# Will this change to a Trainium2 kernel pass its check?

The kernel runs 4 model parts in a row (eva02, gmlpl, whispd, pythia410) on the 8 cores of one Trainium2 chip. It is written with Tile and Bass and kept as a source tree under src/, which a build step joins into one file. The check builds it, runs it in the instruction-level simulator with the race detector on, and compares the outputs with a reference. The source before the change passes.

## The change

~~~diff
--- a/src/common/columns.py
+++ b/src/common/columns.py
@@ -11,6 +11,7 @@
         self.cols = zone.take(f"{prefix}_cols", [128, n], F32)
         self.n, self.bank, self.vectors = n, bank, vectors
         self.scaled = None
+        self.copies = []
     def clear(self, env):
         env.nc.vector.memset(self.rows[:], 0.0)
     def loads(self):
@@ -41,6 +42,10 @@
                 block = self.block(*self.scaled[:2])
                 wait(env.nc.scalar, u)
                 u = s.act(env.nc.scalar.mul(block, block, self.scaled[2]))
+            for tensor, dst, name, n in self.copies:
+                wait(env.nc.scalar, u)
+                u = s.act(env.nc.scalar.copy(dst, self.block(name, n)[:self.widths[name]]))
+                s.keep(u, tensor)
             s.keep(t, ident, self.rows)
             s.keep(u, self.cols)
             return u
--- a/src/eva02/ffn.py
+++ b/src/eva02/ffn.py
@@ -41,8 +41,8 @@
     def statistics(self, i, hid):
         w, s = self.w, self.s
         wait(self.env.nc.vector, hid)
-        st = s.dve(self.env.nc.vector.bn_stats(out=w.hst[:, i, :], in_=w.hid[:, i, :]))
-        s.keep(st, w.hid, w.hst)
+        st = s.dve(self.env.nc.vector.bn_stats(out=w.hst[0][:, i, :], in_=w.hid[:, i, :]))
+        s.keep(st, w.hid, w.hst[0])
         return st
     def multiply(self, i, silu):
         return self.statistics(i, self.product(i, silu))
--- a/src/eva02/own.py
+++ b/src/eva02/own.py
@@ -24,7 +24,7 @@
         wait(nc.scalar, w.ln.read[h])
         copied = s.act(nc.scalar.copy(w.x1[:, ps.cols(h)], ps[h]))
     if pipe:
-        env.fill.put(s, 2, (7, 4))
+        env.fill.put(s, 3, (7, 4))
         pipe.exponential(pipe.round + 1)
         pipe.ahead = True
     done = row_apply_parts(env, s, w.ln, w.xn, w.x1, [t, copied])
@@ -55,22 +55,17 @@
         s.dve(nc.vector.tensor_tensor(out=w.pick[:, b, :n], in0=pick(k, len(slots), i), in1=spread, op=Alu.mult))
     t = s.used[bank] = s.dve(nc.vector.tensor_copy(w.lin[:, rows], lin))
     s.keep(t, w.pick, w.lin, k.ident, k.picks[16][0], *env.arena.homes([bank]))
-def gain_and_bias(env, s, p, k, banks, free):
-    nc, a = env.nc, env.arena
-    wait(nc.vector, free)
-    for i, name in enumerate(("g_hid", "b_hid")):
-        u = s.dve(nc.vector.tensor_copy(p.gbcol[:, :, i], p.cols2.block(name, c.FFK)[:c.FFW, :]))
-    s.keep(u, p.cols2.cols)
-    wait(nc.tensor, u, free, *[s.used.get(bank) for bank in banks])
-    for h, bank in enumerate(banks):
-        for j in range(c.FFK):
-            mm = nc.tensor.matmul(a.bank(bank, 512, 2), lhsT=p.gbcol[:, j, :], rhs=p.wdown[:, j, h * 512:(h + 1) * 512], start=j == 0, stop=j == c.FFK - 1)
-        t = s.pe(mm)
-        wait(nc.scalar, t)
-        u = s.used[bank] = s.act(nc.scalar.copy(p.gbrow[:, h * 512:(h + 1) * 512], a.bank(bank, 512, 2)))
-        s.keep(u, *a.homes([bank]))
+def gain_and_bias(env, p, h, s, bank):
+    nc, cols, ps = env.nc, slice(h * 512, h * 512 + 512), env.arena.bank(bank, 512, 2)
+    for j in range(c.FFK):
+        mm = nc.tensor.matmul(ps, lhsT=p.gbcol[:, j, :], rhs=p.wdown[:, j, cols], start=j == 0, stop=j == c.FFK - 1)
+    t = s.pe(mm)
+    yield
+    wait(nc.scalar, t)
+    u = s.act(nc.scalar.copy(p.gbrow[:, cols], ps))
     s.keep(t, p.gbcol, p.wdown)
     s.keep(u, p.gbrow)
+    return u
 def seed_ffn(env, s, p, k, w, pair, whole):
     eye = k.ident[:32, :32]
     seeds = [(k.ones[:, :32], p.brow[1]), (w.lin[:, :32], p.gb)] + [(eye, high(w.x1)), (eye, w.xo)] * whole
--- a/src/eva02/pieces.py
+++ b/src/eva02/pieces.py
@@ -5,12 +5,12 @@
 class Pieces:
     def __init__(self, env, p, k, w):
         self.env, self.nc, self.p, self.k, self.w, self.last = env, env.nc, p, k, w, w.n - 1
-    def down(self, fill):
+    def turn(self, fill):
         for j in range(c.FFK):
             fill.add(lambda s, bank, j=j: self.turn_hidden(s, bank, (j,), range(self.last)))
-        for i in range(self.last):
-            for h in range(2):
-                fill.add(lambda s, bank, i=i, h=h: self.down_half(s, bank, i, h), needs=i + h == 0)
+    def down(self, fill, i):
+        for h in range(2):
+            fill.add(lambda s, bank, h=h: self.down_half(s, bank, i, h), needs=i + h == 0)
     def gates(self, fill):
         for g in range(2):
             fill.add(lambda s, bank, g=g: self.gate_half(s, bank, g))
@@ -37,8 +37,8 @@
         wait(nc.vector, t, self.made if s is self.section else None)
         u = s.dve(nc.vector.tensor_tensor(out=w.hid[:, i, :], in0=ps, in1=silu[:], op=Alu.mult))
         wait(nc.vector, u)
-        v = s.dve(nc.vector.bn_stats(out=w.hst[:, i, :], in_=w.hid[:, i, :]))
-        s.keep(v, w.hid, w.hst, silu)
+        v = s.dve(nc.vector.bn_stats(out=w.hst[1][:, 0, :], in_=w.hid[:, i, :]))
+        s.keep(v, w.hid, w.hst[1], silu)
         return v
     def turn_hidden(self, s, bank, blocks, slots):
         nc, p, w, n = self.nc, self.p, self.w, len(slots) * 128
--- a/src/eva02/plan.py
+++ b/src/eva02/plan.py
@@ -43,6 +43,7 @@
         env.eva_part_end = {}
         self.w = {w: Wave(env, a["wave_" + w], k, w) for w in c.WAVES}
         self.gbcol = t("e_gbcol", [c.FFW, c.FFK, 2])
+        self.cols2.copies = [(self.gbcol, self.gbcol[:, :, i], n, c.FFK) for i, n in enumerate(("g_hid", "b_hid"))]
         self.gbrow = a["wave_a"].take("e_gbrow", [2, c.D])
         self.gb = a["wave_b"].take("e_gb", [16, c.D])
         self.cols = Columns(env, a["main"], "e", 6, [(n, s("eva02_" + n), 128) for n in ("b_q", "b_k", "b_v")])
@@ -64,7 +65,7 @@
         self.xn = [t(f"e_xn2{i}_{w}", [own, width]) for i in parts]
         self.ln = NormBuffers(zone, f"e_ln2_{w}", own, c.D, k.power)
         self.hid = t(f"e_hid_{w}", [128, n, c.FF])
-        self.hst = t(f"e_hst_{w}", [128, n, STATS], F32)
+        self.hst = [t(f"e_hst{i}_{w}", [128, m, STATS], F32) for i, m in enumerate((2, 1)[:n - 1])]
         self.st_own = t(f"e_st_own_{w}", [own, 8, STATS], F32)
         self.mv = t(f"e_mv_{w}", [own, 3], F32)
         self.diag = t(f"e_diag_{w}", [own, 2, 32])
--- a/src/eva02/steps.py
+++ b/src/eva02/steps.py
@@ -101,17 +101,17 @@
         s.keep(ready[-3:], pairs[2], pairs[3])
         s.keep(ready, p.cols2.cols)
         s.used[6] = ready
-        own.seed_attention(env, s, p, k, wb, pair, ready)
         silu = [g.silu(i) for i in range(2)]
         hid, turned = [], []
         for i in range(2):
             hid.append(g.product(i, silu[i]))
             turned.append(ffn.turn_hidden(env, s, p, k, w, i, (6, 7)[i], hid[i], on_act=i == 1))
+            if i == 0:
+                own.seed_attention(env, s, p, k, wb, pair, ready)
         for i in range(2):
             g.statistics(i, hid[i])
             ffn.down_slot(env, s, p, w, i, i, turned[i], hid[i])
         s.keep(own.sum_attention(env, s, k, wb, pair), pairs[pair])
-        own.gain_and_bias(env, s, p, k, (6, 7), turned)
 def scale(env, k, p, wave, slots, bank, pieces=0):
     with Section(env, f"eva_scale_{wave}") as s:
         env.fill.put(s, pieces)
--- a/src/gmlpl/steps.py
+++ b/src/gmlpl/steps.py
@@ -31,7 +31,7 @@
     with Section(env, "gmlp_mix_a") as s:
         ps_done, mv = shared_stats.collect(env, s, k, w.st_all, w.mv, w.n, 6, c.EPS)
         s.keep(ps_done, pairs[3])
-        env.fill.put(s, 2, (7, 3))
+        env.fill.put(s, 5, (7, 3, 2, 7, 2), hold=True)
         normed = spatial.norm_gate(env, s, p, w, mv)
         mixed = spatial.mix(env, s, p, k, w, (4, 5, 6), normed, ps_done)
         s.keep(mixed, pairs[2], pairs[3], w.u)
--- a/src/schedule.py
+++ b/src/schedule.py
@@ -8,6 +8,7 @@
 from src.common.warm import Fill
 from src.eva02 import config as ec
 from src.eva02 import load as eload
+from src.eva02 import own
 from src.eva02 import steps as eva
 from src.eva02.attention import Pipeline
 from src.eva02.pieces import Pieces as EvaPieces
@@ -46,7 +47,9 @@
     eload.second(env, e, stream)
     eva.project(env, k, e, pipe)
     source = Source(env, w, k, env.fill)
-    source.add_values(env.fill, 2)
+    for h in range(2):
+        env.fill.add(lambda s, bank, h=h: own.gain_and_bias(env, e, h, s, bank))
+    source.add_keys(env.fill)
     eload.third(env, e, stream)
     wload.ffn_weights(env, w, stream)
     with meet(env, "a", ea.land[:]) as m:
@@ -61,21 +64,21 @@
             m.gather(part[:], SPREAD, a=16)
     gload.rows(env, g, stream, after=ea.rows[-1])
     wload.attention_weights(env, w, stream)
-    with meet(env, "b", eb.land[:]) as m:
+    with meet(env, "b", e.gb[:], eb.land[:]) as m:
+        m.gather(e.gbrow[:], whisp.TO_ALL)
         eva.attend(env, pipe)
         m.scatter(eb.part[:], a=16)
+    eva.low(env, e, "a")
     with meet(env, "a", ea.st_own[:], ea.land[:]) as m:
         eva.gate_and_down(env, k, e, 2)
-        m.scatter(ea.hst[:], STATS_TO_OWNERS, a=16)
+        m.scatter(ea.hst[0][:], STATS_TO_OWNERS, a=16)
         m.scatter(ea.part[:], a=16)
-    eva.low(env, e, "a")
-    with meet(env, "b", e.gb[:], eb.rows[0][:]) as m:
-        m.gather(e.gbrow[:], whisp.TO_ALL)
+    env.fill.urge(g.cols.piece(env, k.ident))
+    eva.scale(env, k, e, "a", range(2), 6, pieces=2)
+    eva.seeds(env, k, e, 1)
+    with meet(env, "b", eb.rows[0][:]) as m:
         eva.own_norm(env, k, e, "b", 2)
         m.gather(eb.xn[0][:], SPREAD, a=16)
-    env.fill.urge(g.cols.piece(env, k.ident))
-    eva.scale(env, k, e, "a", range(2), 6, pieces=1)
-    eva.seeds(env, k, e, 1)
     gload.wout(env, g, stream, after=ea.land)
     with meet(env, "a", *[r[:] for r in ga.rows]) as m:
         eva.finish(env, k, e, "a", 1, OwnNorm(env, ga))
@@ -83,7 +86,7 @@
             m.gather(part[:], SPREAD, a=16)
     with meet(env, "b", env.y0[0:2]) as m:
         m.gather(ea.out[:], TO_DRAM, a=16)
-    eva.pieces(env, k, 3)
+    eva.pieces(env, k, 1, warmers=3)
     eva.gate(env, k, e, "b", [0], (0, 2))
     with meet(env, "a", ga.st_all[:]) as m:
         gmlp.project_in(env, k, g, "a")
@@ -95,14 +98,17 @@
     eva.gate(env, k, e, "b", [1], (0, 0))
     down = EvaPieces(env, e, k, eb)
     down.gates(env.fill)
+    down.turn(env.fill)
+    down.down(env.fill, 0)
+    source.add_values(env.fill, 2)
+    down.down(env.fill, 1)
+    source.add_values(env.fill, 4)
+    down.rest(env.fill)
     with meet(env, "a", eb.st_own[0:32], w.land[:, 0, :], eb.st_own[32:48], ga.land[:], w.xb[:], env.y1[0:2], eb.land[:, 0:2, :], w.mg[:]) as m:
-        m.scatter(eb.hst[:, 0:2, :], STATS_TO_OWNERS, a=16)
+        m.scatter(eb.hst[0][:], STATS_TO_OWNERS, a=16)
         gmlp.mix(env, k, g)
-        down.down(env.fill)
-        source.add_values(env.fill, 4)
-        down.rest(env.fill)
         m.scatter(g.part3[:], whisp.TO_OWNERS, a=wc.OWN)
-        m.scatter(eb.hst[:, 2:3, :], STATS_TO_OWNERS, a=16)
+        m.scatter(eb.hst[1][:], STATS_TO_OWNERS, a=16)
         gmlp.partials(env, k, g)
         m.scatter(ga.part[:], a=16)
         whisp.enter_rows(env, k, w, g.bout, 1)
@@ -117,6 +123,7 @@
         eva.store(env, ea)
         pload.keys(env, q, stream, pcache.CHUNKS[:3], after=w.xn)
         m.gather(w.mix[:], STATS)
+    enter = Enter(env, g, k, gb)
     with meet(env, "a", gb.rows[0][:], w.pays[:]) as m:
         norm = OwnNorm(env, gb)
         eva.finish(env, k, e, "b", 2, norm)
@@ -124,8 +131,6 @@
         m.gather(gb.xn[0][:], SPREAD, a=16)
         whisp.cross_attend(env, k, w)
         m.scatter(w.pay[:], "R (S a) n -> S a R n", a=wc.OWN)
-    eva.pieces(env, k, len(env.fill.left), (7, 6))
-    enter = Enter(env, g, k, gb)
     wload.output_weights(env, w, stream, "co", after=w.mixt)
     pload.keys(env, q, stream, pcache.CHUNKS[3:])
     pload.down(env, q, stream, 1)
--- a/src/whispd/source.py
+++ b/src/whispd/source.py
@@ -6,9 +6,10 @@
         self.env, self.nc, self.p, self.k = env, env.nc, p, k
         for kt in range(c.KT):
             fill.add(lambda s, bank, kt=kt: self.turn(s, bank, kt))
+        self.left = list(range(c.ST))
+    def add_keys(self, fill):
         for g, halves in ((0, (0,)), (0, (1,)), (1, (0, 1))):
             fill.add(lambda s, bank, g=g, halves=halves: self.keys(s, bank, g, halves), needs=halves == (0,))
-        self.left = list(range(c.ST))
     def add_values(self, fill, n):
         for i in self.left[:n]:
             fill.add(lambda s, bank, i=i: self.values(s, bank, i))
--- a/src/whispd/steps.py
+++ b/src/whispd/steps.py
@@ -16,12 +16,12 @@
     with Section(env, "whisp_norm") as s:
         t = row_norm(env, s, [p.ln[0]], [(p.xb[:], p.xn[:], None)], c.EPS)
         s.keep(t, p.xb, p.xn)
-        env.fill.put(s, 4, (7, 5))
-        warm(env, s, k, 1)
+        env.fill.put(s, 3, (7, 5))
+        warm(env, s, k, 2)
 def self_attend(env, k, p):
     with Section(env, "whisp_self") as s:
         ready = turn(env, s, p, k, p.xn, p.ht, (4, 6), "g_a", "b_a", None)
-        warm(env, s, k, 1)
+        warm(env, s, k, 2)
         s.keep(ready, p.xn)
         prime(env, s, k, Act.Exp)
         keys, queries = self_attention.project(env, s, p, k, ready)
~~~

## Review

The diff moves gain_and_bias into fill pieces, adds copies to Columns, splits hst and reorders pieces in src/schedule.py. In which order do the sections, meets and fill pieces stand in src/schedule.py before the change?

~~~text
$ cat -n src/schedule.py | sed -n '22,101p'
22	from src.pythia410 import cache as pcache
23	from src.pythia410 import config as pc
24	from src.pythia410 import load as pload
25	from src.pythia410 import steps as pythia
26	from src.pythia410.plan import Plan as PythiaPlan
27	from src.whispd import config as wc
28	from src.whispd import enter as wenter
29	from src.whispd import load as wload
30	from src.whispd import steps as whisp
31	from src.whispd.plan import Plan as WhispPlan
32	from src.whispd.source import Source
33	ZONES = (("const", 1792), ("front", 43520), ("main", 22528), ("wave_a", 33920), ("wave_b", 44288), ("side", 58496), ("link", 8192))
34	ORDERED = {mybir.EngineType.PE, mybir.EngineType.Activation, mybir.EngineType.DVE, mybir.EngineType.Pool}
35	TO_DRAM = "R (b a) d -> S b (R a) d"
36	STATS_TO_OWNERS = "R (S a) b s -> S (b a) R s"
37	def program(env, k, stream, e, g, w, q):
38	    ea, eb, ga, gb = e.w["a"], e.w["b"], g.w["a"], g.w["b"]
39	    pipe = Pipeline(env, e, k, 2)
40	    e.cols2.clear(env)
41	    w.cols.clear(env)
42	    eload.first(env, e, stream)
43	    wload.mask(env, w)
44	    wload.small(env, w, stream, e.cols2.loads())
45	    wload.source(env, w, stream)
46	    eload.second(env, e, stream)
47	    eva.project(env, k, e, pipe)
48	    source = Source(env, w, k, env.fill)
49	    source.add_values(env.fill, 2)
50	    eload.third(env, e, stream)
51	    wload.ffn_weights(env, w, stream)
52	    with meet(env, "a", ea.land[:]) as m:
53	        eva.attend(env, pipe, 4, turn_over=(e.cols2, w.cols))
54	        m.scatter(ea.part[:], a=16)
55	    gload.win(env, g, stream, after=ea.land)
56	    k.select(env)
57	    with meet(env, "a", *[r[:] for r in ea.rows]) as m:
58	        eva.attend(env, pipe, 3)
59	        eva.own_rows(env, k, e, pipe)
60	        for part in ea.xn:
61	            m.gather(part[:], SPREAD, a=16)
62	    gload.rows(env, g, stream, after=ea.rows[-1])
63	    wload.attention_weights(env, w, stream)
64	    with meet(env, "b", eb.land[:]) as m:
65	        eva.attend(env, pipe)
66	        m.scatter(eb.part[:], a=16)
67	    with meet(env, "a", ea.st_own[:], ea.land[:]) as m:
68	        eva.gate_and_down(env, k, e, 2)
69	        m.scatter(ea.hst[:], STATS_TO_OWNERS, a=16)
70	        m.scatter(ea.part[:], a=16)
71	    eva.low(env, e, "a")
72	    with meet(env, "b", e.gb[:], eb.rows[0][:]) as m:
73	        m.gather(e.gbrow[:], whisp.TO_ALL)
74	        eva.own_norm(env, k, e, "b", 2)
75	        m.gather(eb.xn[0][:], SPREAD, a=16)
76	    env.fill.urge(g.cols.piece(env, k.ident))
77	    eva.scale(env, k, e, "a", range(2), 6, pieces=1)
78	    eva.seeds(env, k, e, 1)
79	    gload.wout(env, g, stream, after=ea.land)
80	    with meet(env, "a", *[r[:] for r in ga.rows]) as m:
81	        eva.finish(env, k, e, "a", 1, OwnNorm(env, ga))
82	        for part in ga.xn:
83	            m.gather(part[:], SPREAD, a=16)
84	    with meet(env, "b", env.y0[0:2]) as m:
85	        m.gather(ea.out[:], TO_DRAM, a=16)
86	    eva.pieces(env, k, 3)
87	    eva.gate(env, k, e, "b", [0], (0, 2))
88	    with meet(env, "a", ga.st_all[:]) as m:
89	        gmlp.project_in(env, k, g, "a")
90	        m.gather(ga.st_rows[:], stats_of(ga.st_all))
91	    wenter.residual_rows(env, w)
92	    wload.output_weights(env, w, stream, "o", after=ga.st_all)
93	    pload.down(env, q, stream, 0)
94	    gmlp.project_main(env, k, g, "a")
95	    eva.gate(env, k, e, "b", [1], (0, 0))
96	    down = EvaPieces(env, e, k, eb)
97	    down.gates(env.fill)
98	    with meet(env, "a", eb.st_own[0:32], w.land[:, 0, :], eb.st_own[32:48], ga.land[:], w.xb[:], env.y1[0:2], eb.land[:, 0:2, :], w.mg[:]) as m:
99	        m.scatter(eb.hst[:, 0:2, :], STATS_TO_OWNERS, a=16)
100	        gmlp.mix(env, k, g)
101	        down.down(env.fill)
~~~

src/schedule.py showed the old order: e.gbrow was gathered in a meet at lines 72-73, after gate_and_down at line 68, and source.add_values stood right after Source at line 48. The changed order depends on Fill, imported there from src.common.warm. How does Fill pick pieces and banks, and what do needs, hold, urge and the return value of a piece do?

~~~text
$ cat -n src/common/warm.py | sed -n '1,80p'
1	from src.common.section import wait
2	BANK = 7
3	def warm(env, s, k, n):
4	    if not n:
5	        return None
6	    from_ident = k.ident[:].unsqueeze(1).to_broadcast([128, 4, 128])
7	    wait(env.nc.tensor, s.used.get(BANK))
8	    for _ in range(n):
9	        mm = env.nc.tensor.matmul(env.arena.bank(BANK), lhsT=k.ident[:], rhs=from_ident, start=True, stop=True)
10	    t = s.pe(mm)
11	    s.keep(t, k.ident, *env.arena.homes([BANK]))
12	    return t
13	def prime(env, s, k, func):
14	    wait(env.nc.scalar, s.primed)
15	    s.primed = s.act(env.nc.scalar.activation(out=k.prime[:], in_=k.ones[:, :1], func=func))
16	    s.keep(s.primed, k.prime, k.ones)
17	class Fill:
18	    def __init__(self, env):
19	        self.env, self.first, self.left, self.held = env, [], [], []
20	    def add(self, work, needs=False):
21	        self.left.append((work, needs))
22	    def urge(self, work):
23	        self.first.append((work, False))
24	    def put(self, s, n=1, banks=(BANK,), hold=False):
25	        found = bool(self.first or self.left)
26	        for i in range(min(n, len(self.first) + len(self.left))):
27	            bank = banks[i % len(banks)]
28	            work, needs = (self.first or self.left).pop(0)
29	            self.settle(s, None if needs else bank)
30	            wait(self.env.nc.tensor, *(s.used.values() if needs else [s.used.get(bank)]))
31	            body = work(s, bank)
32	            next(body)
33	            self.held.append((bank, body))
34	            if not hold:
35	                self.settle(s, bank)
36	        return found
37	    def settle(self, s, bank=None):
38	        for held in [h for h in self.held if bank in (None, h[0])]:
39	            self.held.remove(held)
40	            try:
41	                next(held[1])
42	            except StopIteration as stop:
43	                s.used[held[0]] = stop.value
44	                s.keep(stop.value, *self.env.arena.homes([held[0]]))
~~~

src/common/warm.py answers: put takes urged pieces first, waits on TensorE for s.used of the bank (all of s.used with needs), resumes a piece once, and hold leaves its copy until settle. Where in src/ are pieces put, settled, added or drained, and where do the names gbcol, gbrow, e.gb and hst occur?

~~~text
$ grep -rnE 'fill\.|\bpieces\(|\.settle|gbcol|gbrow|p\.gb\b|e\.gb\b|hst\b|\.keys\(|turn_over|widths' src
src/gmlpl/steps.py:34:        env.fill.put(s, 2, (7, 3))
src/gmlpl/pieces.py:10:            env.fill.add(lambda s, bank, kt=kt: self.turn(s, bank, kt))
src/gmlpl/pieces.py:12:            env.fill.add(lambda s, bank, i=i: self.gate(s, bank, i), needs=i == 0)
src/gmlpl/pieces.py:14:            env.fill.add(lambda s, bank, m=m: self.main(s, bank, m))
src/gmlpl/pieces.py:68:            fill.add(lambda s, bank, m=m: self.mix(s, bank, m))
src/gmlpl/pieces.py:71:                fill.add(lambda s, bank, i=i, h=h: self.partial(s, bank, i, h), needs=i + h == 0)
src/schedule.py:53:        eva.attend(env, pipe, 4, turn_over=(e.cols2, w.cols))
src/schedule.py:69:        m.scatter(ea.hst[:], STATS_TO_OWNERS, a=16)
src/schedule.py:72:    with meet(env, "b", e.gb[:], eb.rows[0][:]) as m:
src/schedule.py:73:        m.gather(e.gbrow[:], whisp.TO_ALL)
src/schedule.py:76:    env.fill.urge(g.cols.piece(env, k.ident))
src/schedule.py:86:    eva.pieces(env, k, 3)
src/schedule.py:99:        m.scatter(eb.hst[:, 0:2, :], STATS_TO_OWNERS, a=16)
src/schedule.py:105:        m.scatter(eb.hst[:, 2:3, :], STATS_TO_OWNERS, a=16)
src/schedule.py:111:        eva.pieces(env, k, 4, (7, 5, 3, 2))
src/schedule.py:118:        pload.keys(env, q, stream, pcache.CHUNKS[:3], after=w.xn)
src/schedule.py:127:    eva.pieces(env, k, len(env.fill.left), (7, 6))
src/schedule.py:130:    pload.keys(env, q, stream, pcache.CHUNKS[3:])
src/schedule.py:159:    eva.pieces(env, k, 3)
src/schedule.py:162:        eva.pieces(env, k, len(env.fill.left))
src/common/warm.py:29:            self.settle(s, None if needs else bank)
src/common/warm.py:35:                self.settle(s, bank)
src/common/section.py:38:            self.env.fill.settle(self)
src/common/columns.py:5:        self.first, n, self.widths = {}, 0, {}
src/common/columns.py:7:            self.first[name], self.widths[name] = n, width
src/common/columns.py:52:        return self.cols[:rows or self.widths[name], at:at + 1]
src/whispd/source.py:8:            fill.add(lambda s, bank, kt=kt: self.turn(s, bank, kt))
src/whispd/source.py:10:            fill.add(lambda s, bank, g=g, halves=halves: self.keys(s, bank, g, halves), needs=halves == (0,))
src/whispd/source.py:14:            fill.add(lambda s, bank, i=i: self.values(s, bank, i))
src/whispd/steps.py:19:        env.fill.put(s, 4, (7, 5))
src/whispd/steps.py:34:        env.fill.put(s, 1)
src/whispd/steps.py:46:        env.fill.put(s, 2, (7, 5))
src/whispd/steps.py:60:        env.fill.put(s, 2, (7, 6))
src/whispd/steps.py:66:            env.fill.put(s, 1)
src/whispd/steps.py:71:        env.fill.put(s, len(env.fill.left), (6, 7))
src/whispd/cross_attention.py:20:    env.fill.put(s, 1, hold=True)
src/whispd/cross_attention.py:27:    env.fill.settle(s)
src/pythia410/steps.py:13:        env.fill.put(s, 3, (7, 5, 3)) or warm(env, s, k, 8)
src/pythia410/steps.py:16:        env.fill.put(s, len(env.fill.left))
src/eva02/plan.py:45:        self.gbcol = t("e_gbcol", [c.FFW, c.FFK, 2])
(76 lines in all)
~~~

The grep answered for puts (src/gmlpl/steps.py:34, src/whispd/steps.py:19 to 71, src/pythia410/steps.py:13 and 16 among others), but listed 40 of 76 lines. gbcol stands at src/eva02/plan.py:45. Which zones and neighbours do gbcol, gbrow, gb, hst and cols2 have there, and which tiles are taken late over another's bytes?

~~~text
$ cat -n src/eva02/plan.py | sed -n '1,80p'
1	from src.common.arena import F32
2	from src.common.columns import Columns
3	from src.common.norm import NormBuffers, STATS
4	from src.eva02 import config as c
5	class Plan:
6	    def __init__(self, env, k):
7	        a, s = env.arena, env.src
8	        t = a["front"].take
9	        self.x = [t(f"e_x{i}", [128, c.D]) for i in range(c.SLOTS)]
10	        self.xn = [t(f"e_xn{i}", [128, c.D]) for i in range(c.SLOTS)]
11	        self.ht = t("e_ht", [128, c.KT, c.TOKENS])
12	        self.wk, self.wq, self.wv = (t(f"e_w{n}", [128, c.KT, c.COLS]) for n in "kqv")
13	        self.cs = t("e_cs", [128, 2, c.SLOTS, 32])
14	        self.csx = t("e_csx", [128, 2, c.SLOTS, 128])
15	        self.ga16 = t("e_ga16", [128, 2, c.KT])
16	        self.ga = t("e_ga", [128, 2, c.KT], F32)
17	        self.raw = t("e_rawk", [128, c.TOKENS])
18	        self.ln1 = [NormBuffers(a["front"], f"e_ln1_{i}", 128, c.D, k.power) for i in range(c.SLOTS)]
19	        self.turnsin = [t("e_turnsin0", [128, c.TOKENS])]
20	        a["front"].rewind()
21	        self.wgu = t("e_wgu", [128, c.KT, 2, c.FF])
22	        self.wdown = t("e_wdown", [c.FFW, c.FFK, c.D])
23	        t = a["main"].take
24	        self.brow = [None, t("e_brow1", [1, c.D])]
25	        self.bgu = t("e_bgu", [1, 2, c.FF])
26	        self.silu = [t(f"e_silu{i}", [128, c.FF]) for i in range(2)]
27	        vec = [(n, s("eva02_" + n), 128) for n in ("g_m", "b_m")] + [(n, s("eva02_" + n), c.FFW) for n in ("g_hid", "b_hid")]
28	        self.cols2 = Columns(env, a["main"], "e2", 6, vec)
29	        env.main_free = a["main"].at
30	        self.brow[0] = t("e_brow0", [1, c.D])
31	        self.cos = t("e_cos", [128, c.TOKENS])
32	        self.sin = t("e_sin", [128, c.TOKENS])
33	        self.rot = t("e_rot", [128, 128])
34	        self.turnsin.append(t("e_turnsin1", [128, 384]))
35	        self.bq8 = t("e_bq8", [128, 1], F32)
36	        self.kk = t("e_kk", [128, c.TOKENS])
37	        self.v = t("e_v", [128, c.SLOTS, c.COLS])
38	        self.neg = [t(f"e_neg{i}", [128, 1], F32) for i in range(2)]
39	        self.sum = [t(f"e_sum{i}", [128, 1], F32) for i in range(2)]
40	        self.p = [t(f"e_p{i}", [128, c.TOKENS]) for i in range(2)]
41	        self.pt = [t(f"e_pt{i}", [128, c.TOKENS]) for i in range(2)]
42	        self.wo = t("e_wo", [128, c.D])
43	        env.eva_part_end = {}
44	        self.w = {w: Wave(env, a["wave_" + w], k, w) for w in c.WAVES}
45	        self.gbcol = t("e_gbcol", [c.FFW, c.FFK, 2])
46	        self.gbrow = a["wave_a"].take("e_gbrow", [2, c.D])
47	        self.gb = a["wave_b"].take("e_gb", [16, c.D])
48	        self.cols = Columns(env, a["main"], "e", 6, [(n, s("eva02_" + n), 128) for n in ("b_q", "b_k", "b_v")])
49	class Wave:
50	    def __init__(self, env, zone, k, w):
51	        t, n, own = zone.take, len(c.WAVES[w]), c.own_rows(w)
52	        self.name, self.slots, self.own, self.n = w, c.WAVES[w], own, n
53	        self.land = t(f"e_land_{w}", [128, n, c.D])
54	        parts, width = range(c.PARTS[w]), c.D // c.PARTS[w]
55	        self.rows = [t(f"e_rows{i}_{w}", [128, n, width]) for i in parts]
56	        self.ht = t(f"e_ht2_{w}", [128, c.KT, n * 128])
57	        self.part = t(f"e_part_{w}", [128, n, c.D])
58	        env.eva_part_end[w] = zone.at
59	        self.raw = t(f"e_raw_{w}", [128, n * 128])
60	        self.q = t(f"e_q_{w}", [128, n * 128])
61	        self.mixt = t(f"e_mixt_{w}", [128, n * 128])
62	        self.xo = t(f"e_xo_{w}", [own, c.D])
63	        self.x1 = t(f"e_x1_{w}", [own, c.D], F32)
64	        self.xn = [t(f"e_xn2{i}_{w}", [own, width]) for i in parts]
65	        self.ln = NormBuffers(zone, f"e_ln2_{w}", own, c.D, k.power)
66	        self.hid = t(f"e_hid_{w}", [128, n, c.FF])
67	        self.hst = t(f"e_hst_{w}", [128, n, STATS], F32)
68	        self.st_own = t(f"e_st_own_{w}", [own, 8, STATS], F32)
69	        self.mv = t(f"e_mv_{w}", [own, 3], F32)
70	        self.diag = t(f"e_diag_{w}", [own, 2, 32])
71	        self.pick = t(f"e_pick_{w}", [128, n, 32])
72	        self.lin = t(f"e_lin_{w}", [16, own])
73	        self.hidt = t(f"e_hidt_{w}", [c.FFW, c.FFK, n * 128])
74	        self.out = env.arena["link"].take(f"e_out_{w}", [own, c.D])
~~~

src/eva02/plan.py answers: e_gbcol lies in main behind env.main_free (lines 29 and 45), e_gbrow in wave_a, e_gb in wave_b, and front is rewound at line 20. Hazard one is a later tenant over e_gbcol. Following env.main_free and q, the PythiaPlan of src/schedule.py: which tiles does src/pythia410/plan.py place there?

~~~text
$ cat -n src/pythia410/plan.py | sed -n '1,60p'
1	from src.common.arena import F32
2	from src.common.columns import Columns
3	from src.common.norm import NormBuffers
4	from src.pythia410 import config as c
5	class Plan:
6	    def __init__(self, env, k):
7	        a, s = env.arena, env.src
8	        zone = a["wave_a"]
9	        zone.rewind()
10	        self.kt = zone.take("p_kt", [128, c.B, c.KEYS])
11	        self.kc = [zone.take(f"p_kc{i}", [128, c.CHUNK, c.COLS]) for i in range(c.B // c.CHUNK)]
12	        assert zone.at <= env.block_diagonal
13	        zone.rewind(env.block_diagonal)
14	        self.qd = zone.take("p_qd", [128, c.B, 2 * c.B])
15	        a["front"].rewind()
16	        self.vc = [a["front"].take(f"p_vc{i}", [128, n, c.COLS]) for i, n in enumerate(c.SPLIT)]
17	        self.wdown = [None, a["front"].take("p_wdown1", [128, c.FK, c.D // 2])]
18	        assert a["front"].at <= env.gmlp_weights
19	        a["front"].rewind(env.gmlp_positions[0])
20	        self.wdown[0] = a["front"].take("p_wdown0", [128, c.FK, c.D // 2])
21	        assert a["front"].at <= env.gmlp_positions[1]
22	        zone = a["side"]
23	        zone.rewind()
24	        t = zone.take
25	        self.wqkv = t("p_wqkv", [128, c.KT, 3, c.COLS])
26	        self.wo = t("p_wo", [128, c.D])
27	        self.bqkv = t("p_bqkv", [1, 3, c.COLS])
28	        self.cs = t("p_cs", [c.B, 2, c.ROT])
29	        self.tab = t("p_tab", [c.B, 2, 4, c.ROT])
30	        self.ha = t("p_ha", [128, c.KT, c.B])
31	        self.hm = t("p_hm", [128, c.KT, c.B])
32	        vec = [(n, s("pythia410_" + n), 128) for n in ("g_a", "b_a", "g_m", "b_m", "b_up")]
33	        self.cols = Columns(env, zone, "p", 6, vec)
34	        assert zone.at <= env.whisp_kept
35	        zone.rewind(env.whisp_source[0])
36	        self.brow = [t(f"p_brow{i}", [1, c.D]) for i in range(2)]
37	        assert zone.at <= env.whisp_source[1]
38	        zone.rewind(env.whisp_outputs)
39	        self.wup = t("p_wup", [128, c.KT, c.FF])
40	        self.hid = t("p_hid", [128, c.FK, c.B])
41	        zone = a["main"]
42	        zone.rewind(env.main_free)
43	        t = zone.take
44	        self.part = t("p_part", [c.B, c.D])
45	        self.land = t("p_land", [c.B, 1, c.D])
46	        assert zone.at <= env.whisp_y[0]
47	        zone.rewind(env.whisp_y[1])
48	        self.x = t("p_x", [c.B, c.D])
49	        self.xn = t("p_xn", [c.B, c.D])
50	        self.ln = NormBuffers(zone, "p_ln", c.B, c.D, k.power)
51	        self.rt = t("p_rt", [c.B, 4, 4, c.ROT], F32)
52	        self.qkv = t("p_qkv", [c.B, 3, c.COLS])
53	        self.vt = t("p_vt", [128, c.B])
54	        self.neg = t("p_neg", [2 * c.B, 1], F32)
55	        self.sum = t("p_sum", [2 * c.B, 1], F32)
56	        self.p = t("p_p", [2 * c.B, c.KEYS])
57	        self.pt = t("p_pt", [128, 2 * c.B])
58	        self.pn = t("p_pn", [1, 2 * c.B])
59	        self.new = t("p_new", [128, c.B], F32)
60	        self.mixt = t("p_mixt", [128, c.B])
~~~

src/eva02/plan.py showed e_gbcol behind env.main_free. Following pload of src/schedule.py, which loads in src/pythia410/load.py fill these tiles, and what do they wait on?

~~~text
$ cat -n src/pythia410/load.py | sed -n '1,50p'
1	from src.pythia410 import config as c
2	def rows(tile, past, first, n):
3	    return [(tile, tile[:, :, h * c.HD:(h + 1) * c.HD], past[first:first + n, h].rearrange("b s e -> s b e")) for h in range(2)]
4	def keys(env, p, stream, chunks, after=None):
5	    stream.load(*[rows(p.kc[i], env.src("pythia410_k_past"), i * c.CHUNK, c.CHUNK) for i in chunks], after=after)
6	def values(env, p, stream, part, after=None):
7	    stream.load(rows(p.vc[part], env.src("pythia410_v_past"), part * c.SPLIT[0], c.SPLIT[part]), after=after)
8	def by_k(env, n):
9	    return env.src("pythia410_w_" + n).rearrange("(k p) n -> p k n", p=128)
10	def attention_weights(env, p, stream, after=None):
11	    s = env.src
12	    small = p.cols.loads() + [(p.cs, p.cs[:, i, :], env.ins["pythia410_" + n][0].partition_broadcast(c.B)) for i, n in enumerate(("cos", "sin"))]
13	    small += [(p.bqkv, p.bqkv[:, i, :], s("pythia410_b_" + n).unsqueeze(0)) for i, n in enumerate(("q", "k", "v"))]
14	    stream.load(small, [(p.wqkv, p.wqkv[:, :, i, :], by_k(env, n)) for i, n in enumerate(("q", "k", "v"))], [(p.wo, p.wo[:], s("pythia410_w_o"))], after=after)
15	def up(env, p, stream, after=None):
16	    stream.load([(p.wup, p.wup[:], by_k(env, "up"))], after=after)
17	def down(env, p, stream, h, after=None):
18	    stream.load([(p.wdown[h], p.wdown[h][:], by_k(env, "down")[:, :, h * 512:(h + 1) * 512])], after=after)
19	def bias_rows(env, p, stream):
20	    stream.load([(p.brow[i], p.brow[i][:], env.src("pythia410_b_" + n).unsqueeze(0)) for i, n in enumerate(("o", "down"))])
~~~

src/pythia410/plan.py lines 16-21 put p_wdown1 and p_vc over front, lines 35-36 put p_brow over env.whisp_source, and load.py loads p_vc in values (lines 6-7), p_wdown and p_brow in lines 17-20. p_part and p_land start at env.main_free (lines 42-45); in src/eva02/plan.py the tiles from e_brow0 to e_wo lie between that point and e_gbcol. Hazard two: pieces the removed drain at src/schedule.py:127 once finished may run after these loads. Where do the later loads and puts stand in src/schedule.py?

~~~text
$ cat -n src/schedule.py | sed -n '98,177p'
98	    with meet(env, "a", eb.st_own[0:32], w.land[:, 0, :], eb.st_own[32:48], ga.land[:], w.xb[:], env.y1[0:2], eb.land[:, 0:2, :], w.mg[:]) as m:
99	        m.scatter(eb.hst[:, 0:2, :], STATS_TO_OWNERS, a=16)
100	        gmlp.mix(env, k, g)
101	        down.down(env.fill)
102	        source.add_values(env.fill, 4)
103	        down.rest(env.fill)
104	        m.scatter(g.part3[:], whisp.TO_OWNERS, a=wc.OWN)
105	        m.scatter(eb.hst[:, 2:3, :], STATS_TO_OWNERS, a=16)
106	        gmlp.partials(env, k, g)
107	        m.scatter(ga.part[:], a=16)
108	        whisp.enter_rows(env, k, w, g.bout, 1)
109	        m.gather(w.y1[:], whisp.TO_ALL)
110	        eva.scale(env, k, e, "b", range(2), 6)
111	        eva.pieces(env, k, 4, (7, 5, 3, 2))
112	        gmlp.finish(env, k, g, "a", ea.out, 1)
113	        m.gather(ga.out[:], TO_DRAM, a=16)
114	        whisp.self_norm(env, k, w)
115	        m.scatter(eb.part[:, 0:2, :], a=16)
116	        whisp.self_attend(env, k, w)
117	        eva.store(env, ea)
118	        pload.keys(env, q, stream, pcache.CHUNKS[:3], after=w.xn)
119	        m.gather(w.mix[:], STATS)
120	    with meet(env, "a", gb.rows[0][:], w.pays[:]) as m:
121	        norm = OwnNorm(env, gb)
122	        eva.finish(env, k, e, "b", 2, norm)
123	        whisp.cross_enter(env, k, w, lambda s: norm.apply(s, eb.out, None))
124	        m.gather(gb.xn[0][:], SPREAD, a=16)
125	        whisp.cross_attend(env, k, w)
126	        m.scatter(w.pay[:], "R (S a) n -> S a R n", a=wc.OWN)
127	    eva.pieces(env, k, len(env.fill.left), (7, 6))
128	    enter = Enter(env, g, k, gb)
129	    wload.output_weights(env, w, stream, "co", after=w.mixt)
130	    pload.keys(env, q, stream, pcache.CHUNKS[3:])
131	    pload.down(env, q, stream, 1)
132	    pload.attention_weights(env, q, stream, after=w.pays)
133	    with meet(env, "a", w.xn[:]) as m:
134	        whisp.join(env, k, w, enter)
135	        m.gather(w.xn2[:], whisp.TO_ALL)
136	    pload.up(env, q, stream, after=w.xn)
137	    pload.values(env, q, stream, 1)
138	    pload.bias_rows(env, q, stream)
139	    gmlp.store(env, ga)
140	    eva.columns(env, k, q.cols)
141	    pythia.turn_keys(env, k, q, pcache.CHUNKS[:3], warmers=3)
142	    with meet(env, "a", gb.st_all[:], w.land[:, 0, :], eb.land[:, 2:3, :], w.y[:]) as m:
143	        m.gather(gb.st_rows[:], stats_of(gb.st_all))
144	        whisp.feed_forward(env, k, w, lambda s: pcache.clear(env, s, q))
145	        m.scatter(w.pd[:], whisp.TO_OWNERS, a=wc.OWN)
146	        m.scatter(eb.part[:, 2:3, :], a=16)
147	        whisp.seed_finish(env, k, w)
148	        gmlp.norm_gate(env, k, g, "b")
149	        pythia.turn_keys(env, k, q, pcache.CHUNKS[3:], (4, 5), (0, 1, 2))
150	        whisp.finish(env, k, w)
151	        m.gather(w.y2own[:], whisp.TO_ALL)
152	    pload.values(env, q, stream, 0, after=w.y)
153	    with meet(env, "b", env.y0[2:5]) as m:
154	        eva.scale(env, k, e, "b", range(2, 3), 6)
155	        eva.finish_rest(env, k, e, 1)
156	        m.gather(eb.out[:], TO_DRAM, a=16)
157	    pcache.tables(env, q)
158	    GmlpPieces(env, g, k, gb).output(env.fill)
159	    eva.pieces(env, k, 3)
160	    with meet(env, "a", gb.land[:], q.land[:, 0, :], env.y1[2:4], q.y[:]) as m:
161	        pythia.tokens(env, k, q, w.y)
162	        eva.pieces(env, k, len(env.fill.left))
163	        m.scatter(gb.part[:], a=16)
164	        whisp.store(env, w)
165	        eva.store(env, eb)
166	        pythia.attend(env, k, q, lambda s: own_rows(env, s, g, k, gb, eb.out, 1))
167	        m.scatter(q.part[:], whisp.TO_OWNERS, a=pc.OWN)
168	        m.gather(gb.out[:], TO_DRAM, a=16)
169	        pythia.finish(env, k, q)
170	        m.gather(q.yown[:], whisp.TO_ALL)
171	    gmlp.store(env, gb)
172	    pythia.store(env, q)
173	def run(tc, ins, outs):
174	    env = Env(tc, ins, outs, ZONES)
175	    nc = env.nc
176	    env.y0 = nc.dram_tensor("y0_all", [ec.SLOTS, 128, ec.D], dt.bfloat16, addr_space="Shared")
177	    env.y1 = nc.dram_tensor("y1_all", [gc.TILES, 128, gc.D], dt.bfloat16, addr_space="Shared")
~~~

src/pythia410/load.py showed that down loads p.wdown[h] with only an optional after. The removed drain leaves pieces to the puts of src/whispd/steps.py listed by the grep at lines 60, 66 and 71. How many pieces does each of these puts take, into which banks, and before which step?

~~~text
$ cat -n src/whispd/steps.py | sed -n '12,90p'
12	    with Section(env, "whisp_enter") as s:
13	        warm(env, s, k, idle)
14	        enter.own_rows(env, s, p, k, bias, pair)
15	def self_norm(env, k, p):
16	    with Section(env, "whisp_norm") as s:
17	        t = row_norm(env, s, [p.ln[0]], [(p.xb[:], p.xn[:], None)], c.EPS)
18	        s.keep(t, p.xb, p.xn)
19	        env.fill.put(s, 4, (7, 5))
20	        warm(env, s, k, 1)
21	def self_attend(env, k, p):
22	    with Section(env, "whisp_self") as s:
23	        ready = turn(env, s, p, k, p.xn, p.ht, (4, 6), "g_a", "b_a", None)
24	        warm(env, s, k, 1)
25	        s.keep(ready, p.xn)
26	        prime(env, s, k, Act.Exp)
27	        keys, queries = self_attention.project(env, s, p, k, ready)
28	        wait(env.nc.tensor, ready)
29	        self_attention.masks(env, s, p, k, (0, 1))
30	        self_attention.attend(env, s, p, k, keys, queries)
31	def cross_enter(env, k, p, beside):
32	    with Section(env, "whisp_cross_in") as s:
33	        seed_rows(env, s, Halves(env.arena, 0, c.T, 384), [(k.ones[:, :c.T], p.brow[0]), (k.ident[:c.T, :c.T], p.xb)])
34	        env.fill.put(s, 1)
35	        s.keep(self_attention.turn_mix(env, s, p, k, 5), p.mixt)
36	        warm(env, s, k, 2)
37	        s.keep(s.now("pe"), p.brow[0], p.xb, k.ones, env.arena.pairs[0])
38	        beside(s)
39	def cross_attend(env, k, p):
40	    a = env.arena
41	    with Section(env, "whisp_cross") as s:
42	        ps = Halves(a, 0, c.T, 384)
43	        ticks = back(env, s, ps, p.mixt, p.wo, None)
44	        s.keep(ticks[-1], p.mixt, p.wo)
45	        t = norm_sum(env, s, p.ln[1], ps, ticks, p.hi, p.xn)
46	        env.fill.put(s, 2, (7, 5))
47	        ready = turn(env, s, p, k, p.xn, p.ht, (4, 6), "g_c", "b_c", t)
48	        warm(env, s, k, 1)
49	        low = low_part(env, s, ps, p.hi, p.lo)
50	        s.keep(ready, p.xn)
51	        prime(env, s, k, Act.Exp)
52	        qs, = heads_t(env, s, p, p.ht, ready, (p.q, p.wcq, (2, 3), "b_cq", 0.125, None))
53	        s.keep(s.now("pe"), p.wcq, p.ht)
54	        warm(env, s, k, 1)
55	        cross_attention.attend(env, s, p, k, [qs, low, ready])
56	def join(env, k, p, other):
57	    a = env.arena
58	    with Section(env, "whisp_join") as s:
59	        prime(env, s, k, Act.Exp)
60	        env.fill.put(s, 2, (7, 6))
61	        ps = Halves(a, 0, c.OWN, 384)
62	        mine = k.own[c.OWN][:]
63	        seed_rows(env, s, ps, [(k.ones[:, :c.OWN], p.brow[1]), (mine, p.hi), (mine, p.lo)])
64	        def beside():
65	            prime(env, s, k, Act.Gelu_apprx_tanh)
66	            env.fill.put(s, 1)
67	        u = cross_attention.weigh(env, s, p, 4, cross_attention.join(env, s, p, k, beside))
68	        ticks = back(env, s, ps, p.cmixt, p.wco, u)
69	        s.keep(ticks[-1], p.cmixt, p.wco, p.brow[1], p.hi, p.lo, k.own[c.OWN], k.ones)
70	        t = norm_sum(env, s, p.ln[2], ps, ticks, p.oh, p.xn2)
71	        env.fill.put(s, len(env.fill.left), (6, 7))
72	        low = low_part(env, s, ps, p.oh, p.ol)
73	        other.out(s, 5, other.stats(s))
74	        s.keep(t, p.xn2)
75	        s.keep(low, a.pairs[0])
76	def feed_forward(env, k, p, beside):
77	    with Section(env, "whisp_ffn") as s:
78	        ready = turn(env, s, p, k, p.xn, p.ht, (4, 6), "g_m", "b_m", None)
79	        beside(s)
80	        warm(env, s, k, 3)
81	        s.keep(s.now("pe"), p.xn)
82	        prime(env, s, k, Act.Gelu_apprx_tanh)
83	        hid = ffn.up(env, s, p, (0, 1, 2), ready)
84	        warm(env, s, k, 2)
85	        ffn.down_partial(env, s, p, 2, hid, ready)
86	        s.keep(hid, env.arena.pairs[0], env.arena.pairs[1])
87	def seed_finish(env, k, p):
88	    with Section(env, "whisp_seed") as s:
89	        eye = k.ident[:c.OWN, :c.OWN]
90	        t = seed_rows(env, s, Halves(env.arena, 0, c.OWN, 384), [(k.ones[:, :c.OWN], p.brow[2]), (eye, p.oh), (eye, p.ol)])
~~~

src/whispd/steps.py answers: cross_enter takes 1 piece, cross_attend 2, join 2, then 1, then all left. Hazards by count: gbrow gathered before its pieces ran; eb.hst[1] scattered before its gate piece; Enter pieces, now queued before gb.xn is gathered, run too early; Source pieces after p_wqkv loads. Which puts and counts does src/eva02 hold?

~~~text
$ grep -rnE 'fill[.,]|fill\.put|pieces=|pieces\)|warmers|^def pieces|KT =|FFK =|FFK,|fill:' src/eva02
src/eva02/config.py:5:KT = D // 128
src/eva02/config.py:10:FFK, FFW = 3, 112
src/eva02/plan.py:22:        self.wdown = t("e_wdown", [c.FFW, c.FFK, c.D])
src/eva02/plan.py:45:        self.gbcol = t("e_gbcol", [c.FFW, c.FFK, 2])
src/eva02/plan.py:73:        self.hidt = t(f"e_hidt_{w}", [c.FFW, c.FFK, n * 128])
src/eva02/steps.py:47:def columns(env, k, *sets, warmers=0):
src/eva02/steps.py:53:        warm(env, s, k, warmers)
src/eva02/steps.py:54:def pieces(env, k, n, banks=(7, 6), warmers=0):
src/eva02/steps.py:57:            env.fill.put(s, n, banks)
src/eva02/steps.py:58:            warm(env, s, k, warmers)
src/eva02/steps.py:115:def scale(env, k, p, wave, slots, bank, pieces=0):
src/eva02/steps.py:117:        env.fill.put(s, pieces)
src/eva02/own.py:27:        env.fill.put(s, 2, (7, 4))
src/eva02/attention.py:9:    def __init__(self, env, p, k, warmers=0):
src/eva02/attention.py:11:        self.warmers = warmers
src/eva02/attention.py:65:        if u % 3 == 0 or self.env.fill.left:
src/eva02/attention.py:92:            self.env.fill.urge(self.rows.pop(0))
src/eva02/attention.py:122:            self.env.fill.put(self.s) or warm(self.env, self.s, self.k, self.warmers)
src/eva02/attention.py:131:        self.env.fill.put(self.s)
src/eva02/attention.py:136:        self.env.fill.put(self.s, 2, (7, 6))
src/eva02/attention.py:139:            self.env.fill.urge(cols.piece(self.env, self.k.ident))
src/eva02/attention.py:141:        self.env.fill.put(self.s, len(columns), (6, 7))
src/eva02/attention.py:148:        self.env.fill.put(self.s, len(self.env.fill.first), (7, 6, 1, 0))
src/eva02/pieces.py:10:            fill.add(lambda s, bank, j=j: self.turn_hidden(s, bank, (j,), range(self.last)))
src/eva02/pieces.py:13:                fill.add(lambda s, bank, i=i, h=h: self.down_half(s, bank, i, h), needs=i + h == 0)
src/eva02/pieces.py:16:            fill.add(lambda s, bank, g=g: self.gate_half(s, bank, g))
src/eva02/pieces.py:18:        fill.add(lambda s, bank: self.turn_hidden(s, bank, range(c.FFK), (self.last,)), needs=True)
src/eva02/pieces.py:20:            fill.add(lambda s, bank, h=h: self.down_half(s, bank, self.last, h), needs=h == 0)
~~~

The grep answers: src/eva02/attention.py puts pieces at lines 122 to 148, own.py at 27, scale at steps.py:117, and FFK is 3. The early hazard is the gather of e.gbrow in the meet of the third attend: how many pieces do lines 122 to 148 take per attend, and are they urged or from the queue?

~~~text
$ cat -n src/eva02/attention.py | sed -n '84,163p'
84	            t = self.mixed[u // 2] = self.s.act(nc.scalar.activation(out=w.mixt[:, slot * 128:(slot + 1) * 128], in_=mix, func=Act.Identity, bias=p.cols("b_v")))
85	            self.s.keep(t, w.mixt, p.cols.cols, self.env.arena.pairs[3])
86	            for half in range(2):
87	                self.rows.append(lambda s, bank, half=half: self.out(s, bank, w, slot, half, u // 2))
88	            if w.name == "a" or self.last:
89	                self.urge_rows()
90	    def urge_rows(self):
91	        while self.rows:
92	            self.env.fill.urge(self.rows.pop(0))
93	    def out(self, s, bank, w, slot, half, i):
94	        nc, p, ps, cols = self.nc, self.p, self.env.arena.bank(bank), slice(half * 512, half * 512 + 512)
95	        wait(nc.tensor, self.mixed.get(i) if s is self.s else None)
96	        t = s.pe(nc.tensor.matmul(ps, lhsT=w.mixt[:, slot * 128:(slot + 1) * 128], rhs=p.wo[:, cols], start=True, stop=True))
97	        yield
98	        on_dve = bank % 2 == 0
99	        wait(nc.vector if on_dve else nc.scalar, t)
100	        u = s.dve(nc.vector.tensor_copy(w.part[:, slot, cols], ps)) if on_dve else s.act(nc.scalar.copy(w.part[:, slot, cols], ps))
101	        s.keep(t, w.mixt, p.wo)
102	        s.keep(u, w.part)
103	        return u
104	    def begin(self, ready, freed):
105	        self.freed = freed
106	        wait(self.nc.tensor, ready)
107	        for u in range(2):
108	            self.scores(u)
109	        for u in range(2):
110	            self.maximum(u)
111	            self.exponential(u)
112	        self.ahead = True
113	    def run(self, rounds):
114	        for _ in range(rounds):
115	            r = self.round
116	            if r + 1 < self.n and not self.ahead:
117	                self.maximum(r + 1)
118	                self.exponential(r + 1)
119	            self.round, self.ahead = r + 1, False
120	            if r + 2 < self.n:
121	                self.scores(r + 2)
122	            self.env.fill.put(self.s) or warm(self.env, self.s, self.k, self.warmers)
123	            if r < self.n:
124	                self.normalize(r)
125	                self.transpose(r)
126	            if 0 <= r - 1 < self.n:
127	                self.copy(r - 1)
128	                self.values(r - 1)
129	    def turn_over(self, columns):
130	        r, self.round = self.round, self.round + 1
131	        self.env.fill.put(self.s)
132	        self.copy(r - 1)
133	        self.values(r - 1)
134	        self.maximum(r + 1)
135	        self.scores(r + 2)
136	        self.env.fill.put(self.s, 2, (7, 6))
137	        warm(self.env, self.s, self.k, 4)
138	        for cols in columns:
139	            self.env.fill.urge(cols.piece(self.env, self.k.ident))
140	        self.exponential(r + 1)
141	        self.env.fill.put(self.s, len(columns), (6, 7))
142	        self.normalize(r)
143	        self.transpose(r)
144	    def finish(self):
145	        self.last = True
146	        self.urge_rows()
147	        self.run(self.n + 1 - self.round)
148	        self.env.fill.put(self.s, len(self.env.fill.first), (7, 6, 1, 0))
~~~

src/eva02/attention.py answers: run puts one per round, turn_over asks for 1, 2 and len(columns) in its round, cols.piece is urged at line 139, and b's out pieces are urged in finish. Hazard now foremost: src/eva02/pieces.py:20 down_half for slot 2 left to join may read e_wdown after pload.down at src/schedule.py:131. Which sizes decide that p_wdown1 overlaps e_wdown, and which function holds the hold=True put?

~~~text
$ grep -rnE '^([A-Z_]+, )*(B|FK|SPLIT|FF|FFK|D|KT|ST|COLS|KEYS)(, [A-Z_]+)* = |hold=True|def (attend|join|take|rewind|load|homes|gate_half|down_half)\b|env\.gmlp_(weights|positions) =|not_before|release' src
src/gmlpl/config.py:2:D = 768
src/gmlpl/config.py:3:KT = D // 128
src/gmlpl/plan.py:11:        env.gmlp_weights = a["front"].at
src/gmlpl/plan.py:16:        env.gmlp_positions = at, a["front"].at
src/common/arena.py:10:    def take(self, name, shape, dtype=BF16):
src/common/arena.py:20:    def rewind(self, to=None):
src/common/arena.py:35:    def homes(self, banks):
src/common/stream.py:8:    def load(self, *groups, queue="sp", after=None):
src/whispd/self_attention.py:28:def attend(env, s, p, k, keys, queries):
src/whispd/config.py:3:D = 768
src/whispd/config.py:4:KT = D // 128
src/whispd/config.py:10:COLS = HEADS * HD
src/whispd/config.py:13:ST = SRC // 128
src/whispd/config.py:14:FF = 384
src/whispd/config.py:15:FK = FF // 128
src/whispd/steps.py:56:def join(env, k, p, other):
src/whispd/cross_attention.py:8:def attend(env, s, p, k, queries):
src/whispd/cross_attention.py:20:    env.fill.put(s, 1, hold=True)
src/whispd/cross_attention.py:49:def join(env, s, p, k, beside):
src/pythia410/config.py:2:D = 1024
src/pythia410/config.py:3:KT = D // 128
src/pythia410/config.py:4:B = 48
src/pythia410/config.py:7:COLS = 128
src/pythia410/config.py:9:KEYS = PAST + 1
src/pythia410/config.py:10:FF = 512
src/pythia410/config.py:11:FK = FF // 128
src/pythia410/config.py:15:SPLIT = (36, 12)
src/pythia410/steps.py:23:def attend(env, k, p, beside):
src/build.py:158:def load(name):
src/eva02/config.py:4:D = 1024
src/eva02/config.py:5:KT = D // 128
src/eva02/config.py:8:COLS = HEADS * HD
src/eva02/config.py:9:FF = 336
src/eva02/config.py:10:FFK, FFW = 3, 112
src/eva02/steps.py:59:def attend(env, pipe, rounds=None, turn_over=None):
src/eva02/attention.py:21:    def take(self):
src/eva02/pieces.py:21:    def gate_half(self, s, bank, g):
src/eva02/pieces.py:57:    def down_half(self, s, bank, i, h):
~~~

The grep answers: pythia410 SPLIT (36, 12), COLS 128, FK 4, D 1024 and eva02 KT 8, FF 336, FFK 3, D 1024 decide the overlap, and the hold=True put lies in cross_attention.attend. p_vc ends at 48*128*2 = 12288; e_wdown spans 10752 to 16896, so p_wdown1, 12288 to 16384, overlaps it in partitions 0 to 111. How does take in src/common/arena.py allocate a tile, and does it keep lifetimes?

~~~text
$ cat -n src/common/arena.py | sed -n '1,50p'
1	from concourse import mybir
2	BF16, F32, U8 = mybir.dt.bfloat16, mybir.dt.float32, mybir.dt.uint8
3	WIDTH = {BF16: 2, F32: 4, U8: 1}
4	BASE = 16512
5	TOP = 229312
6	HOME = (0, 0, 1, 1, 2, 2, 3, 4)
7	class Zone:
8	    def __init__(self, nc, name, start, end):
9	        self.nc, self.name, self.start, self.end, self.at, self.high = nc, name, start, end, start, start
10	    def take(self, name, shape, dtype=BF16):
11	        size = WIDTH[dtype]
12	        for n in shape[1:]:
13	            size *= n
14	        size = (size + 31) // 32 * 32
15	        assert self.at + size <= self.end, f"zone {self.name}: {name} needs {size} bytes, {self.end - self.at} left"
16	        tensor = self.nc.alloc_sbuf_tensor_at(name, list(shape), dtype, offset=self.at)
17	        self.at += size
18	        self.high = max(self.high, self.at)
19	        return tensor
20	    def rewind(self, to=None):
21	        self.at = self.start if to is None else to
22	class Arena:
23	    def __init__(self, nc, zones):
24	        self.nc = nc
25	        assert nc.sbuf_base <= BASE
26	        self.slab = nc.alloc_sbuf_tensor("arena", [128, TOP - nc.sbuf_base], U8)
27	        at, self.zones = BASE, {}
28	        for name, size in zones:
29	            self.zones[name] = Zone(nc, name, at, at + size)
30	            at += size
31	        assert at <= TOP, f"zones reach {at - TOP} bytes past the end"
32	        self.pairs = [nc.alloc_psum_tensor(f"banks{i}", [128, 1 + (i < 3), 512], F32) for i in range(5)]
33	    def __getitem__(self, name):
34	        return self.zones[name]
35	    def homes(self, banks):
36	        return [self.pairs[i] for i in sorted({HOME[b] for b in banks})]
37	    def bank(self, i, n=512, rows=128):
38	        return self.pairs[HOME[i]][:rows, i % 2 if i < 6 else 0, :n]
39	    def bank16(self, i, n=1024, rows=128):
40	        return self.pairs[HOME[i]][:].bitcast(BF16)[:rows, i % 2 if i < 6 else 0, :n]
41	    def pair(self, i, n=512, rows=128):
42	        return self.pairs[i][:rows, :, :n]
~~~

src/common/arena.py lines 10-19 answer: take allocates at a fixed offset and keeps no lifetimes; how Tile treats the late read was not shown. The value of ST and the section code were not read either. With six value pieces, two of the pieces from EvaPieces on remain at the removed drain. What does the check say of the changed kernel?

## Verdict

1. The change removes the drain at src/schedule.py:127 and regroups the fill queue. Fill.put (src/common/warm.py:24-35) takes queued pieces first in, first out.
2. Count from EvaPieces on: gates 2, turns 3, down 2, values 2, down 2, values 4 (if ST is at least 6, not read), rest 3: total 18. Puts: mix 5, eva.pieces 4, self_norm 3, cross_enter 1, cross_attend 2, cross_attention.attend 1: total 16. The two down_half pieces of slot 2 remain.
3. Before, the drain ran them ahead of pload.down(1) at line 131. Now join's put at src/whispd/steps.py:60 runs them after it.
4. In front, e_wgu ends at 8*2*336*2 = 10752 and e_wdown at 10752+3*1024*2 = 16896 (src/eva02/plan.py:20-22). p_vc ends at 48*128*2 = 12288, and p_wdown1 at 12288+4*512*2 = 16384 (src/pythia410/plan.py:15-17). The load overwrites e_wdown while the two pieces still need it. This risk weighs most and likely fires as a read of another tensor's bytes.
5. Early gbrow pieces: the g_hid copies run in turn_over, and own_rows now puts 3; both pieces likely precede the gather. The exact rounds were not read, so this is open.
6. Enter's pieces, queued before gb.xn is gathered, stand behind these two, so they likely stay in join. Banks 2 and 3 in mix and the moved seed_attention stay open.

Forecast: bad read.

## The check

~~~text
tile_stack_eva02_gmlpl_whispd_pythia410.py: 50 modules, 2858 lines
E   concourse.bass_interp.WorkerFailure: Worker process crashed during simulation: 1 (exit code 1), 2 (exit code 1), 3 (exit code 1), 4 (exit code 1), 5 (exit code 1), 6 (exit code 1), 7 (exit code 1), 8 (exit code 1)
E   Worker 1 raised RuntimeError: Attempt to read data for sbuf tensor timed_kernel/e_wdown_155 (id: 52) accessed memory that's potentially conflicting with
E     - timed_kernel/p_wdown1_347 (debug: Some(OpDebugInfo(OpDebugInfoData { op_name: None, tensorizer_id: None, filename: Some("tile_stack_eva02_gmlpl_whispd_pythia410.py"), lineno: Some(106), bass_funcname: Some("common_arena__Zone.take"), kernel_name: Some("test_tile_stack_eva02_gmlpl_whispd_pythia410:timed_kernel"), 
E    [len(self.mem_ids) = 274]
E   caused by RuntimeError: in instruction I-2738: OpDebugInfo(OpDebugInfoData { op_name: None, tensorizer_id: None, filename: Some("tile_stack_eva02_gmlpl_whispd_pythia410.py"), lineno: Some(656), bass_funcname: Some("eva02_pieces__Pieces.down_half"), kernel_name: Some("test_tile_stack_eva02_gmlpl_whispd_pythia410:timed_kernel"), 
E   (The other workers' errors are in this exception's `raised`, and on stderr.)
1 failed
~~~

## Finding the cause

The check answers: down_half read e_wdown after p_wdown1 had been written over it, as the count of two remaining pieces suggested. A load of p_wdown1 behind join is the likely cure. How does load in src/common/stream.py order the groups?

~~~text
$ cat -n src/common/stream.py | sed -n '1,40p'
1	RING = 12
2	class Stream:
3	    def __init__(self, env, ring=RING):
4	        self.env = env
5	        self.sems = [env.tc.alloc_semaphore(f"load_{i}") for i in range(ring)]
6	        self.next, self.gate = 0, env.tc.alloc_semaphore("load_gate")
7	        self.queues = {"sp": env.nc.sync, "act": env.nc.scalar}
8	    def load(self, *groups, queue="sp", after=None):
9	        issue = self.queues[queue]
10	        done = {}
11	        with self.env.tc.tile_critical(name="load", done=done):
12	            if after is not None:
13	                issue.keepalive_nop([issue.lower_ap(after[:])]).then_inc(self.gate, 1)
14	                done[(self.gate, 1)] = [after[:]]
15	            for group in groups:
16	                sem = self.sems[self.next % len(self.sems)]
17	                self.next += 1
18	                count = 0
19	                for _, out, src in group:
20	                    issue.dma_start(out=out, in_=src).then_inc(sem, 16)
21	                    count += 16
22	                done[(sem, count)] = list({id(t): t[:] for t, _, _ in group}.values())
~~~

The check put the failing read in down_half of src/eva02/pieces.py. Moving one load cures one tile; the two late pieces may read others too. Which tiles do turn_hidden and down_half read and write?

~~~text
$ cat -n src/eva02/pieces.py | sed -n '1,80p'
1	from concourse.mybir import AluOpType as Alu
2	from concourse.mybir import ActivationFunctionType as Act
3	from src.common.section import wait
4	from src.eva02 import config as c
5	class Pieces:
6	    def __init__(self, env, p, k, w):
7	        self.env, self.nc, self.p, self.k, self.w, self.last = env, env.nc, p, k, w, w.n - 1
8	    def turn(self, fill):
9	        for j in range(c.FFK):
10	            fill.add(lambda s, bank, j=j: self.turn_hidden(s, bank, (j,), range(self.last)))
11	    def down(self, fill, i):
12	        for h in range(2):
13	            fill.add(lambda s, bank, h=h: self.down_half(s, bank, i, h), needs=i + h == 0)
14	    def gates(self, fill):
15	        for g in range(2):
16	            fill.add(lambda s, bank, g=g: self.gate_half(s, bank, g))
17	    def rest(self, fill):
18	        fill.add(lambda s, bank: self.turn_hidden(s, bank, range(c.FFK), (self.last,)), needs=True)
19	        for h in range(2):
20	            fill.add(lambda s, bank, h=h: self.down_half(s, bank, self.last, h), needs=h == 0)
21	    def gate_half(self, s, bank, g):
22	        nc, p, w, i = self.nc, self.p, self.w, self.last
23	        ps = self.env.arena.bank(bank, c.FF)
24	        nc.tensor.matmul(ps, lhsT=self.k.ones[:], rhs=p.bgu[:, g, :], start=True, stop=False)
25	        for kt in range(c.KT):
26	            mm = nc.tensor.matmul(ps, lhsT=w.ht[:, kt, i * 128:(i + 1) * 128], rhs=p.wgu[:, kt, g, :], start=False, stop=kt == c.KT - 1)
27	        t = s.pe(mm)
28	        s.keep(t, w.ht, p.wgu, p.bgu, self.k.ones)
29	        yield
30	        silu = p.silu[0]
31	        if g == 0:
32	            wait(nc.scalar, t)
33	            u = self.made = s.act(nc.scalar.activation(out=silu[:], in_=ps, func=Act.Silu))
34	            self.section = s
35	            s.keep(u, silu)
36	            return u
37	        wait(nc.vector, t, self.made if s is self.section else None)
38	        u = s.dve(nc.vector.tensor_tensor(out=w.hid[:, i, :], in0=ps, in1=silu[:], op=Alu.mult))
39	        wait(nc.vector, u)
40	        v = s.dve(nc.vector.bn_stats(out=w.hst[1][:, 0, :], in_=w.hid[:, i, :]))
41	        s.keep(v, w.hid, w.hst[1], silu)
42	        return v
43	    def turn_hidden(self, s, bank, blocks, slots):
44	        nc, p, w, n = self.nc, self.p, self.w, len(slots) * 128
45	        ps = self.env.arena.bank16(bank, len(blocks) * n, c.FFW).rearrange("p (j n) -> p j n", n=n)
46	        for at, j in enumerate(blocks):
47	            for b, i in enumerate(slots):
48	                tr = nc.tensor.transpose(ps[:, at, b * 128:(b + 1) * 128], w.hid[:, i, j * c.FFW:(j + 1) * c.FFW], self.k.ident[:])
49	        t = s.pe(tr)
50	        s.keep(t, w.hid, self.k.ident)
51	        yield
52	        wait(nc.scalar, t)
53	        for at, j in enumerate(blocks):
54	            u = s.act(nc.scalar.activation(out=w.hidt[:, j, slots[0] * 128:slots[0] * 128 + n], in_=ps[:, at, :], func=Act.Identity, scale=p.cols2("g_hid", j)))
55	        s.keep(u, w.hidt, p.cols2.cols)
56	        return u
57	    def down_half(self, s, bank, i, h):
58	        nc, p, w, cols = self.nc, self.p, self.w, slice(h * 512, (h + 1) * 512)
59	        ps = self.env.arena.bank(bank)
60	        for j in range(c.FFK):
61	            mm = nc.tensor.matmul(ps, lhsT=w.hidt[:, j, i * 128:(i + 1) * 128], rhs=p.wdown[:, j, cols], start=j == 0, stop=j == c.FFK - 1)
62	        t = s.pe(mm)
63	        yield
64	        wait(nc.scalar, t)
65	        u = s.act(nc.scalar.copy(w.part[:, i, cols], ps))
66	        s.keep(t, w.hidt, p.wdown)
67	        s.keep(u, w.part)
68	        return u
~~~

The queue behind the two late pieces holds those of Enter, which join also drains. They are queued at src/schedule.py:126 of the changed kernel. Which tiles do the pieces in src/gmlpl/pieces.py read?

~~~text
$ cat -n src/gmlpl/pieces.py | sed -n '1,64p'
1	from concourse.mybir import AluOpType as Alu
2	from concourse.mybir import ActivationFunctionType as Act
3	from src.common.section import wait
4	from src.common.shared_stats import turn_out
5	from src.gmlpl import config as c
6	class Enter:
7	    def __init__(self, env, p, k, w):
8	        self.env, self.nc, self.p, self.k, self.w, self.made = env, env.nc, p, k, w, []
9	        for kt in range(0, c.KT, 2):
10	            env.fill.add(lambda s, bank, kt=kt: self.turn(s, bank, kt))
11	        for i in range(w.n):
12	            env.fill.add(lambda s, bank, i=i: self.gate(s, bank, i), needs=i == 0)
13	        for m in range(c.CK):
14	            env.fill.add(lambda s, bank, m=m: self.main(s, bank, m))
15	    def turn(self, s, bank, kt):
16	        nc, p, w = self.nc, self.p, self.w
17	        ps = self.env.arena.bank16(bank, 4 * 128).rearrange("p (j n) -> p j n", j=2)
18	        for j in range(2):
19	            for b in range(2):
20	                tr = nc.tensor.transpose(ps[:, j, b * 128:(b + 1) * 128], w.rows[0][:, b, (kt + j) * 128:(kt + j + 1) * 128], self.k.ident[:])
21	        t = s.pe(tr)
22	        yield
23	        wait(nc.scalar, t)
24	        for j in range(2):
25	            u = s.act(nc.scalar.activation(out=w.ht[:, kt + j, :], in_=ps[:, j, :], func=Act.Identity, scale=p.cols("g_a", kt + j), bias=p.cols("b_a", kt + j)))
26	        s.keep(t, *w.rows, self.k.ident)
27	        s.keep(u, w.ht, p.cols.cols)
28	        return u
29	    def gate(self, s, bank, i):
30	        nc, p, w = self.nc, self.p, self.w
31	        ps = self.env.arena.bank(bank, c.CH)
32	        nc.tensor.matmul(ps, lhsT=self.k.ones[:], rhs=p.bv[:], start=True, stop=False)
33	        for kt in range(c.KT):
34	            mm = nc.tensor.matmul(ps, lhsT=w.ht[:, kt, i * 128:(i + 1) * 128], rhs=p.win[:, kt, 1, :], start=False, stop=kt == c.KT - 1)
35	        t = s.pe(mm)
36	        yield
37	        wait(nc.scalar, t)
38	        u = s.act(nc.scalar.activation(out=p.v[w.tiles[i]][:], in_=ps, func=Act.Gelu_apprx_tanh))
39	        s.keep(t, w.ht, p.win, p.bv, self.k.ones)
40	        s.keep(u, p.v[w.tiles[i]])
41	        self.made.append(u)
42	        return u
43	    def main(self, s, bank, m):
44	        nc, p, w = self.nc, self.p, self.w
45	        ps = self.env.arena.bank(bank, w.n * 128)
46	        for kt in range(c.KT):
47	            mm = nc.tensor.matmul(ps, lhsT=p.win[:, kt, 0, m * 128:(m + 1) * 128], rhs=w.ht[:, kt, :], start=kt == 0, stop=kt == c.KT - 1)
48	        t = s.pe(mm)
49	        yield
50	        wait(nc.scalar, t)
51	        u = s.act(nc.scalar.activation(out=w.u[:, m, :], in_=ps, func=Act.Gelu_apprx_tanh, bias=p.cols("b_u", m)))
52	        s.keep(t, w.ht, p.win)
53	        s.keep(u, w.u, p.cols.cols)
54	        return u
55	    def stats(self, s):
56	        for i, tile in enumerate(self.w.tiles):
57	            wait(self.nc.vector, self.made[i])
58	            t = s.dve(self.nc.vector.bn_stats(out=self.w.vst[:, i, :], in_=self.p.v[tile][:]))
59	            s.keep(t, self.p.v[tile])
60	        return t
61	    def out(self, s, bank, ready):
62	        s.keep(turn_out(self.env, s, self.k, self.w.vst, self.w.st_rows, bank, ready), *self.env.arena.homes([bank]))
63	class Pieces:
64	    def __init__(self, env, p, k, w):
~~~

src/common/stream.py shows each load in its own critical block with ring semaphores per group. src/eva02/pieces.py shows down_half reading hidt and wdown and writing part; src/gmlpl/pieces.py shows Enter's pieces reading gb and gmlp tiles. Of these only wdown has been shown to lie under a load that precedes join. Does the kernel pass with that load behind join?

The message names e_wdown, read by down_half of src/eva02/pieces.py while its bytes were last written through p_wdown1. In front, e_wdown spans 10752 to 16896 and p_wdown1 spans 12288 to 16384. The change deleted eva.pieces(env, k, len(env.fill.left), (7, 6)) in src/schedule.py. That drain ran what cross_attend had left before pload.down(env, q, stream, 1). By the count of pieces against puts, the two down_half pieces of slot 2 of wave b remain there. They are now taken by the first put in join, env.fill.put(s, 2, (7, 6)) at src/whispd/steps.py:60. That section stands behind the load in program order, so the load overwrites the weights first. The load belongs behind join, which keeps the removed drain out.

~~~diff
--- a/src/schedule.py
+++ b/src/schedule.py
@@ -133,11 +133,11 @@
         m.scatter(w.pay[:], "R (S a) n -> S a R n", a=wc.OWN)
     wload.output_weights(env, w, stream, "co", after=w.mixt)
     pload.keys(env, q, stream, pcache.CHUNKS[3:])
-    pload.down(env, q, stream, 1)
     pload.attention_weights(env, q, stream, after=w.pays)
     with meet(env, "a", w.xn[:]) as m:
         whisp.join(env, k, w, enter)
         m.gather(w.xn2[:], whisp.TO_ALL)
+    pload.down(env, q, stream, 1)
     pload.up(env, q, stream, after=w.xn)
     pload.values(env, q, stream, 1)
     pload.bias_rows(env, q, stream)
~~~

The read of e_wdown should no longer meet p_wdown1, since both down_half pieces should run in join before the load. The kernel likely passes. The remaining risk is another tile or order of the change that the first error had hidden, such as the banks held in gmlp.mix or a shifted ring semaphore.

~~~text
tile_stack_eva02_gmlpl_whispd_pythia410.py: 50 modules, 2858 lines
Relative error of output 0 in the simulator: 5.281e-03
Relative error of output 1 in the simulator: 6.379e-03
Relative error of output 2 in the simulator: 7.812e-03
Relative error of output 3 in the simulator: 8.293e-03
1 passed
~~~

The fix was run again with one part left out at a time (lines of the changed kernel):
- src/schedule.py:136: needed; without it: E   concourse.bass_interp.WorkerFailure: Worker process crashed during simulation: 1 (exit code 1), 2 (exit code 1), 3 (exit code 1), 4 (exit code 1), 5 (exit code 1), 6 (exit code 1), 7 (exit code 1)
- src/schedule.py:141: needed; without it: E   concourse.bass_interp.WorkerFailure: Worker process crashed during simulation: 1 (exit code 1), 2 (exit code 1), 3 (exit code 1), 4 (exit code 1), 5 (exit code 1), 6 (exit code 1), 7 (exit code 1)

## Why

The change deleted the drain eva.pieces(env, k, len(env.fill.left), (7, 6)), which stood before pload.down(env, q, stream, 1) in src/schedule.py. By count, if ST is at least 6, two down_half pieces of wave b were left for the puts in join, behind that load. In zone front, p_wdown1 lies inside e_wdown. The check stopped in down_half, reading e_wdown where p_wdown1 conflicted. With the load moved behind join, the kernel passed; without either half of that move it failed. The runs do not isolate the number of pieces left.

In these runs, the kernel passed where the pieces reading e_wdown stood before the load of p_wdown1, by the drain or by the later load, and the check stopped in down_half where pieces were left behind that load.

Read before the verdict: src/schedule.py:22-101, src/common/warm.py:1-80, src/eva02/plan.py:1-80, src/pythia410/plan.py:1-60, src/pythia410/load.py:1-50, src/schedule.py:98-177, src/whispd/steps.py:12-90, src/eva02/attention.py:84-163, src/common/arena.py:1-50.
